# Will this change to a Trainium2 kernel pass its check?

The kernel runs 3 model parts in a row (eva02, sana, gemma270) on the 8 cores of one Trainium2 chip. It is written with Tile and Bass and kept as a source tree under src/, which a build step joins into one file. The check builds it, runs it in the instruction-level simulator with the race detector on, and compares the outputs with a reference. The source before the change passes.

## The change

~~~diff
--- a/src/eva02/attend.py
+++ b/src/eva02/attend.py
@@ -60,6 +60,9 @@
 def run(m, L):
     peaks.whole(m, L, 0, (0, 2))
     peaks.half(m, L, 1, 0, (4, 5))
+    for tile in (2, 3):
+        qkv.project_v(m, L, tile)
+    qkv.keep_v(m, L, 0, m.act)
     qkv.project(m, L, "q", 4, 5, 6, 7)
     qkv.correct(m, L, "q", 1)
     rope.products_beside(m, L, "q", 1, 0)
@@ -70,9 +73,10 @@
         qkv.project_v(m, L, tile)
     peaks.join(m, L, 1)
     peaks.half(m, L, 2, 0, (5, 4))
+    scores(m, L, 1)
     for tile in (6, 7):
         qkv.project_v(m, L, tile)
-    qkv.keep_v(m, L, 1, m.act)
+    qkv.keep_v(m, L, 1, m.dve)
     L.early_free = [L.v_done]
     m.stream.done("e_qkv", L.v_done)
     L.mixT_at = []
@@ -83,7 +87,7 @@
                 peaks.join(m, L, tile + 1)
             if tile + 2 < TILES:
                 peaks.half(m, L, tile + 2, 0)
-        scores(m, L, s + 1)
+            scores(m, L, s + 1)
         if tile == 1:
             rope.combine(m, L, "q", 1, peaks.next_bank(L), m.act)
         values(m, L, s)
--- a/src/eva02/layer.py
+++ b/src/eva02/layer.py
@@ -36,28 +36,27 @@
     qkv.project(m, L, "k", 3)
     norm_in.token_parts(m, L, 0)
     rope.over_std(m, L, 0, dve)
-    norm_in.stats(m, L, 5, 6)
+    norm_in.stats(m, L, 5, 6, 7)
     norm_in.turn_token_parts(m, L, 0, 6, act)
     norm_in.turn(m, L, 5, act)
     rope.tables(m, L, 0, (6, 7), (act, act))
-    cols.turn(7)
     qkv.project(m, L, "k", 4)
     norm_in.turn(m, L, 6, act)
+    qkv.project(m, L, "k", 5)
+    norm_in.turn(m, L, 7, act)
+    norm_in.join(m, L, 1)
+    norm_in.scale(m, L, "v", pool, strided)
     norm_in.weight_sums(m, L, "qk", strided, 7)
     qkv.project(m, L, "q", 0, 1)
+    cols.turn(6)
     norm_in.weight_parts(m, L, "qk", cols, 7)
-    norm_in.stats(m, L, 7)
-    qkv.project(m, L, "k", 5)
-    norm_in.turn(m, L, 7, act)
+    qkv.project(m, L, "k", 6)
     norm_in.turn_weight_parts(m, L, "qk", 7, act)
-    norm_in.join(m, L, 1)
-    norm_in.scale(m, L, "v", pool, strided)
+    norm_in.token_parts(m, L, 1)
+    rope.over_std(m, L, 1, dve)
     qkv.project(m, L, "q", 2, 3)
-    qkv.project(m, L, "k", 6)
     for n in "kq":
         qkv.correct(m, L, n, 0)
-    norm_in.token_parts(m, L, 1)
-    rope.over_std(m, L, 1, dve)
     qkv.project(m, L, "k", 7)
     norm_in.turn_token_parts(m, L, 1, 6, act)
     norm_in.weight_sums(m, L, "v", strided, 7)
@@ -68,15 +67,12 @@
     norm_in.turn_weight_parts(m, L, "v", 1, act)
     rope.products(m, L, "q", 0, 1)
     rope.combine(m, L, "k", 0, 3, act)
+    rope.products(m, L, "k", 1, 2)
     for tile in (0, 1):
         qkv.project_v(m, L, tile)
-    rope.products(m, L, "k", 1, 2)
     rope.combine(m, L, "q", 0, 5, act)
-    for tile in (2, 3):
-        qkv.project_v(m, L, tile)
     rope.combine(m, L, "k", 1, 4, act)
     m.preload("Exp")
-    qkv.keep_v(m, L, 0, act)
 def rest(m, L, cols, rows, with_half, meanwhile):
     clear_old(m, L)
     marks = project.project(m, L, rows)
--- a/src/schedule.py
+++ b/src/schedule.py
@@ -51,19 +51,18 @@
         hello = m.exchange.hello(E.arm_at["k", 1])
         attend.run(m, E)
         m.preload("Silu")
-        m.stream.issue(upto="e_o2")
-        tokens.load_own(m, E)
-        rows.load(m.sp, ROWS)
-        scols.load(m.sp)
-        gcols.load(m.sp)
+        small = [lambda: rows.load(m.sp, ROWS), lambda: scols.load(m.sp), lambda: gcols.load(m.sp), lambda: tokens.load_own(m, E)]
+        for load, upto in zip(small, ("e_gate0", "e_up0", "e_gate1", "e_up1")):
+            m.stream.issue(upto=upto)
+            load()
         m.stream.issue(upto=m.stream.loads[14].name)
         m.sp.wait(hello)
+        load_cache(m, G, "k", E.early_free)
         project.trade(m, E)
         scols.turn(3)
         gcols.turn(4)
         turn_keys = lambda groups, banks, lane=m.act: [cache.turn_keys(m, G, n, bank, lane) for n, bank in zip(groups, banks)]
-        beside_norm = lambda i: i and turn_keys((0, 1, 2, 3), (2, 3, 7, 2))
-        load_cache(m, G, "k", [E.recv_at, *E.early_free])
+        beside_norm = lambda i: turn_keys(*(((0, 1, 2), (4, 5, 6)), ((3, 4, 5), (2, 3, 7)))[i])
         eva02.rest(m, E, cols, rows, lambda half, mark: norm_in.moments(m, S, half, mark), beside_norm)
         load_cache(m, G, "v", [E.recv_at, E.own_free])
         m.stream.issue(upto="s_up0")
@@ -72,9 +71,9 @@
         there = []
         def beside_norm():
             there.append(m.exchange.to_first("y0", y0_all, E.y, E.y_at))
-            turn_keys((4, 5, 6), (6, 0, 1))
+            turn_keys((6, 7), (6, 0))
         def beside_state():
-            turn_keys((7, 8, 9), (4, 5, 6), m.dve)
+            turn_keys((8, 9), (4, 5), m.dve)
             gemma_tables.build(m, G, gcols)
         sana.to_norm(m, S, scols, rows, beside_norm, beside_state)
         m.stream.issue()
~~~

## Review

The diff moves V projections and scores in attend.py, reorders the statistics in layer.py and moves cache loads in schedule.py. What do the lines of src/eva02/attend.py say about banks and scores?

~~~text
$ cat -n src/eva02/attend.py | sed -n '1,80p'
1	from concourse import mybir
2	from src.eva02 import peaks, qkv, rope
3	OP = mybir.AluOpType
4	ACT = mybir.ActivationFunctionType
5	SUMS = 7
6	TILES = 8
7	def scores(m, L, step):
8	    tile, part = divmod(step, 2)
9	    pair = 2 * ((step + 1) % 2)
10	    at = slice(tile * 128, (tile + 1) * 128)
11	    for h in range(2):
12	        m.bank_wait(pair + h)
13	    for j in range(4):
14	        key = (4 * part + j) * 128
15	        for h in range(2):
16	            out = m.psum.bank(pair + h)[:, j * 128 : (j + 1) * 128]
17	            q, k = (L.arm[n][peaks.rows(h), :] for n in "qk")
18	            m.nc.tensor.matmul(out, k[:, key : key + 128], q[:, at], start=j == 0, stop=False, skip_group_check=True)
19	    m.pe.wait(L.row_at[tile])
20	    for h in range(2):
21	        row = L.peaks[peaks.rows(h), at].unsqueeze(1).to_broadcast([64, 4, 128])
22	        inst = m.nc.tensor.matmul(m.psum.bank(pair + h), L.minus[peaks.rows(h), :], row, start=False, stop=True, skip_group_check=True)
23	    m.act.wait(m.pe.mark(inst), L.p_free[step % 3])
24	    src = m.psum.banks(pair, 2).rearrange("p a b -> p (a b)")
25	    mark = m.act.mark(m.nc.scalar.activation(L.p[:, step % 3, :], src, ACT.Exp, bias=m.const["zero"][:, 0:1], scale=0.125))
26	    m.bank_free(mark, pair, pair + 1)
27	    L.p_at[step % 3] = mark
28	def values(m, L, step):
29	    tile, part = divmod(step, 2)
30	    m.pe.wait(L.p_at[step % 3], L.va_at, L.row_at.get(tile + 1) if part else None)
31	    if part == 0:
32	        m.bank_wait(SUMS)
33	    for j in range(4):
34	        for h in range(2):
35	            out = m.psum.bank(SUMS)[:, h * 65 : h * 65 + 65]
36	            at = h * 512 + j * 128
37	            inst = m.nc.tensor.matmul(
38	                out, L.p[:, step % 3, at : at + 128], L.va[:, 4 * part + j, h, 0:65], start=part + j + h == 0, stop=part == 1 and j == 3, skip_group_check=True
39	            )
40	    L.p_free[step % 3] = m.pe.mark(inst)
41	def divide(m, L, tile):
42	    v, dve = m.nc.vector, m.dve
43	    dve.wait(L.p_free[(2 * tile + 1) % 3])
44	    src = m.psum.bank(SUMS, 130).rearrange("p (h e) -> p h e", e=65)
45	    over = L.over[:, tile, :]
46	    dve.wait(dve.mark(v.reciprocal(over, src[:, :, 64])))
47	    out = L.mix[:, tile, :].rearrange("p (h e) -> p h e", h=2)
48	    L.mix_at[tile] = dve.mark(v.tensor_tensor(out, src[:, :, 0:64], over.unsqueeze(2).to_broadcast([128, 2, 64]), OP.mult))
49	    m.bank_free(L.mix_at[tile], SUMS)
50	def turn_mix(m, L, tiles, bank, lane):
51	    m.pe.wait(*(L.mix_at[tile] for tile in tiles))
52	    m.bank_wait(bank)
53	    ps = m.psum.half_words(bank, 128 * len(tiles))
54	    for i, tile in enumerate(tiles):
55	        inst = m.nc.tensor.transpose(ps[:, i * 128 : (i + 1) * 128], L.mix[:, tile, :], m.const["eye"])
56	    lane.wait(m.pe.mark(inst))
57	    copy = m.nc.scalar.copy if lane is m.act else m.nc.vector.tensor_copy
58	    L.mixT_at.append(lane.mark(copy(L.mixT[:, tiles[0] * 128 : tiles[-1] * 128 + 128], ps)))
59	    m.bank_free(L.mixT_at[-1], bank)
60	def run(m, L):
61	    peaks.whole(m, L, 0, (0, 2))
62	    peaks.half(m, L, 1, 0, (4, 5))
63	    qkv.project(m, L, "q", 4, 5, 6, 7)
64	    qkv.correct(m, L, "q", 1)
65	    rope.products_beside(m, L, "q", 1, 0)
66	    peaks.half(m, L, 1, 1, (0, 1))
67	    peaks.move(m, L, 0, 4, True, m.act)
68	    scores(m, L, 0)
69	    for tile in (4, 5):
70	        qkv.project_v(m, L, tile)
71	    peaks.join(m, L, 1)
72	    peaks.half(m, L, 2, 0, (5, 4))
73	    for tile in (6, 7):
74	        qkv.project_v(m, L, tile)
75	    qkv.keep_v(m, L, 1, m.act)
76	    L.early_free = [L.v_done]
77	    m.stream.done("e_qkv", L.v_done)
78	    L.mixT_at = []
79	    for tile in range(TILES):
80	        s = 2 * tile
~~~

The lines show scores using banks 2 and 3 for an even step and banks 0 and 1 for an odd step, and values waiting for L.va_at. The diff also moves qkv.keep_v and project_v. Which banks, tiles and marks do project_v and keep_v of src/eva02/qkv.py use?

~~~text
$ cat -n src/eva02/qkv.py | sed -n '1,80p'
1	from concourse import mybir
2	from src.eva02 import norm_in
3	OP = mybir.AluOpType
4	ACT = mybir.ActivationFunctionType
5	BANKS = {("k", 0): 3, ("k", 1): 4, ("q", 0): 5, ("q", 1): 6}
6	def project(m, L, n, *tiles):
7	    for tile in tiles:
8	        g, i = divmod(tile, 4)
9	        if i == 0:
10	            m.bank_wait(BANKS[n, g])
11	        m.pe.wait(L.xT_at[tile], L.wg_at[n])
12	        out = m.psum.bank(BANKS[n, g])[:, i * 128 : (i + 1) * 128]
13	        for k in range(8):
14	            m.nc.tensor.matmul(out, L.wg[n][:, k, :], L.xT[:, k, tile * 128 : (tile + 1) * 128], start=i + k == 0, stop=False, skip_group_check=True)
15	def correct(m, L, n, g):
16	    m.pe.wait(L.ax_at[g], L.aw_at[n])
17	    at, i = slice(g * 512, (g + 1) * 512), norm_in.NAMES.index(n)
18	    L.raw_at[n, g] = m.pe.mark(m.nc.tensor.matmul(m.psum.bank(BANKS[n, g]), L.aw[:, i, :], L.ax[:, at], start=False, stop=True, skip_group_check=True))
19	def project_v(m, L, tile):
20	    bank, at = 7 - tile // 4, slice(tile * 128, (tile + 1) * 128)
21	    if tile % 4 == 0:
22	        m.bank_wait(bank)
23	    m.pe.wait(L.xT_at[tile], L.wg_at["v"], L.ax_at[tile // 4], L.aw_at["v"])
24	    out = m.psum.bank(bank)[:, (tile % 4) * 128 : (tile % 4 + 1) * 128]
25	    for k in range(8):
26	        m.nc.tensor.matmul(out, L.xT[:, k, at], L.wg["v"][:, k, :], start=k == 0, stop=False)
27	    L.v_done = m.pe.mark(m.nc.tensor.matmul(out, L.ax[:, at], L.aw[:, 2, :], start=False, stop=True))
28	def keep_v(m, L, g, lane):
29	    lane.wait(L.v_done, L.va_ones, L.rstd_at[g])
30	    bank, tiles = 7 - g, range(4 * g, 4 * g + 4)
31	    src = m.psum.bank(bank).rearrange("p (t h e) -> p t h e", t=4, h=2)
32	    if lane is m.act:
33	        for tile in tiles:
34	            out = L.va[:, tile, :, 0:64]
35	            L.va_at = m.act.mark(m.nc.scalar.activation(out, src[:, tile % 4, :, :], ACT.Identity, bias=m.const["zero"][:, 0:1], scale=L.rstd[:, tile : tile + 1]))
36	    else:
37	        over = L.rstd[:, tiles[0] : tiles[-1] + 1].unsqueeze(2).to_broadcast([128, 4, 64])
38	        for h in range(2):
39	            L.va_at = lane.mark(lane.e.tensor_tensor(L.va[:, tiles[0] : tiles[-1] + 1, h, 0:64], src[:, :, h, :], over, OP.mult))
40	    m.bank_free(L.va_at, bank)
~~~

The lines showed that keep_v leaves one L.va_at, so moving the second keep_v to m.dve may drop the wait for the m.act half. The diff also changes src/schedule.py, where loads of the cache and of small columns move. What is the schedule around these loads before the change?

~~~text
$ cat -n src/schedule.py | sed -n '1,80p'
1	from concourse import mybir
2	from src.common import consts, order
3	from src.common.arena import Shelf
4	from src.common.exchange import Exchange
5	from src.common.machine import Machine
6	from src.common.stream import Stream
7	from src.eva02 import attend, layer as eva02, project, tokens
8	from src.eva02.plan import Plan as EvaPlan, loads as eva_loads
9	from src.gemma270 import cache, layer as gemma, tables as gemma_tables
10	from src.gemma270.plan import Plan as GemmaPlan, cols as gemma_cols, load_cache, loads as gemma_loads
11	from src.sana import layer as sana, norm_in
12	from src.sana.plan import Plan as SanaPlan, loads as sana_loads
13	EVA_COLS = [("eva02_g_m", 8), ("eva02_b_m", 8), ("eva02_g_hid", 11), ("eva02_b_hid", 11), ("eva02_b_q", 1), ("eva02_b_k", 1), ("eva02_b_v", 1)]
14	SANA_COLS = [("sana_g_a", 9), ("sana_b_a", 9), ("sana_g_m", 9), ("sana_b_m", 9), ("sana_b_q", 9), ("sana_b_mup", 12)]
15	ROWS = [("eva02_b_gate", 0, 0), ("sana_b_o", 0, 1344), ("eva02_b_up", 32, 0), ("sana_b_mdown", 32, 1344)]
16	ROWS += [("sana_b_k", 64, 0), ("sana_b_v", 64, 1152), ("eva02_b_o", 96, 0), ("eva02_b_down", 96, 1024)]
17	def store(nc, pid, out, sent, own, a=0, b=128):
18	    if a == 0:
19	        nc.sync.dma_start(out=order.blocks(out[:, :])[0], in_=own)
20	    target = out[:, :].rearrange("(p s) d -> p s d", s=8)
21	    source = sent.rearrange("(s p) d -> p s d", s=8)
22	    nc.sync.dma_start(out=target[a:b, 1:8], in_=source[a:b, 1:8], cond=pid == 0)
23	def program(tc, ins, outs):
24	    nc = tc.nc
25	    y0_all = nc.dram_tensor("y0_all", [1024, 1024], outs[0].dtype)[:, :]
26	    y1_all = nc.dram_tensor("y1_all", [1024, 1152], outs[0].dtype)[:, :]
27	    m = Machine(tc, ins)
28	    m.stream, m.exchange = Stream(m), Exchange(m)
29	    m.stream.plan(eva_loads(ins) + sana_loads(ins) + gemma_loads(ins))
30	    E = EvaPlan(m)
31	    S = SanaPlan(m, E.y)
32	    G = GemmaPlan(m, S.y)
33	    shelf = Shelf(m.sbuf, "c", "const")
34	    consts.place(m, shelf)
35	    cols = consts.Columns(m, shelf, "e", EVA_COLS)
36	    scols = consts.Columns(m, shelf, "s", SANA_COLS)
37	    gcols = consts.Columns(m, shelf, "g", gemma_cols())
38	    rows = consts.Rows(m, shelf, 2496)
39	    strided = consts.Strided(m, shelf, "eva02_g_a", "eva02_b_a")
40	    with m.section("eva02"):
41	        consts.load(m, m.act)
42	        tokens.load_all(m, E, lambda: strided.load(m.sp))
43	        consts.build(m)
44	        for x in (cols, scols, gcols):
45	            x.clear()
46	        cols.load(m.sp)
47	        eva02.begin(m, E)
48	        eva02.fill(m, E)
49	        rows.clear()
50	        eva02.projections(m, E, cols, strided)
51	        hello = m.exchange.hello(E.arm_at["k", 1])
52	        attend.run(m, E)
53	        m.preload("Silu")
54	        m.stream.issue(upto="e_o2")
55	        tokens.load_own(m, E)
56	        rows.load(m.sp, ROWS)
57	        scols.load(m.sp)
58	        gcols.load(m.sp)
59	        m.stream.issue(upto=m.stream.loads[14].name)
60	        m.sp.wait(hello)
61	        project.trade(m, E)
62	        scols.turn(3)
63	        gcols.turn(4)
64	        turn_keys = lambda groups, banks, lane=m.act: [cache.turn_keys(m, G, n, bank, lane) for n, bank in zip(groups, banks)]
65	        beside_norm = lambda i: i and turn_keys((0, 1, 2, 3), (2, 3, 7, 2))
66	        load_cache(m, G, "k", [E.recv_at, *E.early_free])
67	        eva02.rest(m, E, cols, rows, lambda half, mark: norm_in.moments(m, S, half, mark), beside_norm)
68	        load_cache(m, G, "v", [E.recv_at, E.own_free])
69	        m.stream.issue(upto="s_up0")
70	    with m.section("sana"):
71	        m.preload("Gelu_apprx_tanh")
72	        there = []
73	        def beside_norm():
74	            there.append(m.exchange.to_first("y0", y0_all, E.y, E.y_at))
75	            turn_keys((4, 5, 6), (6, 0, 1))
76	        def beside_state():
77	            turn_keys((7, 8, 9), (4, 5, 6), m.dve)
78	            gemma_tables.build(m, G, gcols)
79	        sana.to_norm(m, S, scols, rows, beside_norm, beside_state)
80	        m.stream.issue()
~~~

The early cache loads are a further hazard. The over_std call also moved ahead of correct. Which tiles does src/eva02/rope.py write in over_std, tables, products and combine?

~~~text
$ cat -n src/eva02/rope.py | sed -n '1,80p'
1	from concourse import mybir
2	from src.eva02.qkv import BANKS
3	OP = mybir.AluOpType
4	def over_std(m, L, g, lane):
5	    at = slice(g * 4, g * 4 + 4)
6	    lane.wait(L.trig_at, L.rstd_at[g])
7	    over = L.rstd[:, at].unsqueeze(2).unsqueeze(3).to_broadcast([128, 4, 32, 2])
8	    for i in range(2):
9	        dst = L.wide[:, at, i, :].rearrange("p t (d r) -> p t d r", r=2)
10	        L.wide_at[g] = lane.mark(lane.e.tensor_tensor(dst, L.trig[:, i, at, :].unsqueeze(3).to_broadcast([128, 4, 32, 2]), over, OP.mult))
11	def tables(m, L, g, banks, lanes):
12	    m.pe.wait(L.wide_at[g], m.const["eye_at"])
13	    L.tables_at[g] = []
14	    for i, (bank, lane) in enumerate(zip(banks, lanes)):
15	        copy = m.nc.scalar.copy if lane is m.act else m.nc.vector.tensor_copy
16	        m.bank_wait(bank)
17	        for t in range(4):
18	            for h in range(2):
19	                out = m.psum.bank(bank)[64 * h : 64 * h + 64, t * 128 : (t + 1) * 128]
20	                inst = m.nc.tensor.matmul(out, L.wide[:, 4 * g + t, i, :], m.const["eye"], start=True, stop=True)
21	        lane.wait(m.pe.mark(inst))
22	        L.tables_at[g].append(lane.mark(copy(L.trigT[:, i, g * 512 : (g + 1) * 512], m.psum.bank(bank))))
23	        m.bank_free(L.tables_at[g][-1], bank)
24	def products(m, L, n, g, slot):
25	    v, dve = m.nc.vector, m.dve
26	    dve.wait(L.raw_at[n, g], L.tables_at[g], L.turn_free.get(slot))
27	    x = m.psum.bank(BANKS[n, g]).unsqueeze(1).to_broadcast([128, 2, 512])
28	    done = dve.mark(v.tensor_tensor(L.t[:, slot, :, :], x, L.trigT[:, :, g * 512 : (g + 1) * 512], OP.mult))
29	    L.products_at[n, g] = (slot, done)
30	    m.bank_free(done, BANKS[n, g])
31	def products_beside(m, L, n, g, slot):
32	    at, g_ = slice(g * 512, (g + 1) * 512), m.nc.gpsimd
33	    m.act.wait(L.raw_at[n, g])
34	    x = L.x[:, 0, 0:512]
35	    copied = m.act.mark(m.nc.scalar.copy(x, m.psum.bank(BANKS[n, g])))
36	    m.bank_free(copied, BANKS[n, g])
37	    m.pool.wait(copied, L.tables_at[g], L.turn_free.get(slot))
38	    for i in range(2):
39	        done = m.pool.mark(g_.tensor_tensor(L.t[:, slot, i, :], x, L.trigT[:, i, at], OP.mult))
40	    L.products_at[n, g] = (slot, done)
41	def combine(m, L, n, g, bank, lane):
42	    at, t = slice(g * 512, (g + 1) * 512), m.nc.tensor
43	    slot, done = L.products_at[n, g]
44	    m.pe.wait(done, m.const["eye_at"])
45	    m.bank_wait(bank)
46	    t.matmul(m.psum.bank(bank), m.const["eye"], L.t[:, slot, 0, :], start=True, stop=False)
47	    summed = L.turn_free[slot] = m.pe.mark(t.matmul(m.psum.bank(bank), m.const["swap"], L.t[:, slot, 1, :], start=False, stop=True))
48	    lane.wait(summed)
49	    copy = m.nc.scalar.copy if lane is m.act else m.nc.vector.tensor_copy
50	    L.arm_at[n, g] = lane.mark(copy(L.arm[n][:, at], m.psum.bank(bank)))
51	    m.bank_free(L.arm_at[n, g], bank)
~~~

The lines of src/eva02/rope.py showed over_std writing only the group slice of L.wide and combine leaving L.arm_at on the given lane. The scores lines name no wait for L.arm_at, and the call for step 1 moves earlier. Which waits and banks does src/eva02/peaks.py provide?

~~~text
$ cat -n src/eva02/peaks.py | sed -n '1,80p'
1	from concourse import mybir
2	OP = mybir.AluOpType
3	X = mybir.AxisListType.X
4	BANKS = (4, 5, 6)
5	def rows(h):
6	    return slice(64 * h, 64 * h + 64)
7	def next_bank(L):
8	    L.bank_turn = getattr(L, "bank_turn", -1) + 1
9	    return BANKS[L.bank_turn % len(BANKS)]
10	def score(m, L, tile, half, banks):
11	    m.pe.wait(L.arm_at["q", tile // 4], L.arm_at["k", half])
12	    for bank in banks:
13	        m.bank_wait(bank)
14	    for h, bank in enumerate(banks):
15	        q, k = (L.arm[n][rows(h), :] for n in "qk")
16	        inst = m.nc.tensor.matmul(m.psum.bank(bank), q[:, tile * 128 : (tile + 1) * 128], k[:, half * 512 : half * 512 + 512], start=True, stop=True)
17	    L.scored[tile, half] = m.pe.mark(inst)
18	def whole(m, L, tile, pairs):
19	    for half in range(2):
20	        score(m, L, tile, half, [pair + half for pair in pairs])
21	    m.dve.wait(L.filled)
22	    for h, pair in enumerate(pairs):
23	        m.dve.wait(L.scored[tile, 1])
24	        src = m.psum.banks(pair, 2).rearrange("p a b -> p (a b)")
25	        L.rounded[tile] = m.dve.mark(m.nc.vector.tensor_reduce(L.spread[:, tile, 64 * h : 64 * h + 1], src, X, OP.max))
26	        m.bank_free(L.rounded[tile], pair, pair + 1)
27	def half(m, L, tile, half, banks=None):
28	    banks = banks or [next_bank(L), next_bank(L)]
29	    score(m, L, tile, half, banks)
30	    for h, bank in enumerate(banks):
31	        m.dve.wait(L.scored[tile, half])
32	        L.peak_at[tile, half] = m.dve.mark(m.nc.vector.tensor_reduce(L.peak[:, tile, h, half : half + 1], m.psum.bank(bank), X, OP.max))
33	        m.bank_free(L.peak_at[tile, half], bank)
34	def join(m, L, tile):
35	    m.dve.wait(L.peak_at[tile, 1], L.filled)
36	    first, second = L.peak[:, tile, :, 0], L.peak[:, tile, :, 1]
37	    L.rounded[tile] = m.dve.mark(m.nc.vector.tensor_tensor(L.spread[:, tile, 0:128:64], first, second, OP.max))
38	def move(m, L, tile, bank, fresh, lane):
39	    m.pe.wait(L.rounded[tile], L.filled)
40	    if fresh:
41	        m.bank_wait(bank)
42	    out = m.psum.bank(bank)[:, 384:512]
43	    lane.wait(m.pe.mark(m.nc.tensor.matmul(out, L.spread[:, tile, :], m.const["eye"], start=fresh, stop=True, skip_group_check=True)))
44	    copy = m.nc.scalar.copy if lane is m.act else m.nc.vector.tensor_copy
45	    L.row_at[tile] = lane.mark(copy(L.peaks[:, tile * 128 : (tile + 1) * 128], out))
46	    if fresh:
47	        m.bank_free(L.row_at[tile], bank)
~~~

The lines of src/eva02/peaks.py close the ordering of L.arm for scores step 1, because score on the tensor engine waits for L.arm_at of q and of the k half it reads. The next hazard is the earlier load of the key cache without E.recv_at. Where does src/gemma270/plan.py place the cache and which lane issues its load?

~~~text
$ cat -n src/gemma270/plan.py | sed -n '1,80p'
1	import concourse.bass as bass
2	from src.common.arena import BF16, FP32, Shelf
3	from src.common.machine import Batch
4	from src.common.stream import Load, ktiles
5	from src.gemma270 import config as C
6	class Plan:
7	    def __init__(self, m, y1):
8	        self.y1 = y1
9	        s = m.sbuf
10	        self.k = s.place("g_k", [128, C.SEQS, C.TILES, 2, 128], BF16, "early", 0)
11	        self.v = s.place("g_v", [128, C.SEQS, C.TILES, 2, 128], BF16, "early", 17408)
12	        w = Shelf(s, "g", "work", 33792)
13	        self.one_plus = w.put("one_plus", [128, 20], FP32)
14	        self.gain = w.put("gain", [128, 5, 2], FP32)
15	        self.rot = w.put("rot", [128, 2, 5, 2], FP32)
16	        self.xT = w.put("xT", [128, C.KT, 2], FP32)
17	        self.sq = w.put("sq", [128, 80], FP32)
18	        self.rstd = w.put("rstd", [128, 5], FP32)
19	        self.diag = w.put("diag", [128, 6, 16], FP32)
20	        self.tmp = w.put("tmp", [128, 80], FP32)
21	        self.h = w.put("h", [128, C.KT, 2], BF16)
22	        self.xsq = w.put("xsq", [128, C.KT, 10], FP32)
23	        self.qkv = w.put("qkv", [128, 12, 2], FP32)
24	        self.a = w.put("a", [128, 5, 2, 2], FP32)
25	        self.b = w.put("b", [128, 5, 2, 2], FP32)
26	        self.q16 = w.put("q16", [128, 2, 2, 4], BF16)
27	        self.k16 = w.put("k16", [128, 2, 2], BF16)
28	        self.s = w.put("s", [128, 2, C.TILES + 1, 4], FP32)
29	        self.p = w.put("p", [128, 2, C.TILES + 1, 4], BF16)
30	        self.peak = w.put("peak", [128, 8], BF16)
31	        self.diag16 = w.put("diag16", [128, 8], BF16)
32	        self.top = w.put("top", [128, 8], FP32)
33	        self.sums = w.put("sums", [128, 8], FP32)
34	        self.fresh = w.put("fresh", [128, 2, 2, 4], FP32)
35	        self.mix = w.put("mix", [128, 8, 2], BF16)
36	        self.y = w.put("y", [128, C.KT, 2], FP32)
37	        self.xm = w.put("xm", [128, C.KT, 2], FP32)
38	        self.h2 = w.put("h2", [128, C.KT, C.TOKENS], BF16)
39	        self.gelu = w.put("gelu", [128, 2, C.TOKENS], FP32)
40	        self.hid = w.put("hid", [128, 2, C.TOKENS], BF16)
41	        self.part = w.put("part", [128, C.KT, C.TOKENS], FP32)
42	        self.fin = w.put("fin", [128, C.KT, C.TOKENS], FP32)
43	        self.xs = w.put("xs", [128, C.KT, C.TOKENS], FP32)
44	        self.xrow = w.put("xrow", [128, C.D], FP32)
45	        self.rows = w.put("rows", [128, C.D], BF16)
46	        self.all = m.exchange.box("g_all", [128, 8, C.KT, 2], FP32)
47	        self.parts = m.exchange.box("g_parts", [128, 8, C.KT * C.TOKENS], FP32)
48	def cols():
49	    n = lambda x: "gemma270_" + x
50	    return [(n("g_a"), 5), (n("g_a2"), 5), (n("g_m"), 5), (n("g_m2"), 5), (n("g_qn"), 2), (n("g_kn"), 2), (n("cos"), 1), (n("sin"), 1)]
51	def loads(ins):
52	    w = {k: ins["gemma270_w_" + k] for k in ("q", "k", "v", "o", "gate", "up", "down")}
53	    return [
54	        Load("g_q0", [(0, [128, 5, 640], ktiles(w["q"], 0, 640))]),
55	        Load("g_q1k", [(0, [128, 5, 384], ktiles(w["q"], 640, 1024)), (1920, [128, 5, 256], ktiles(w["k"], 0, 256))]),
56	        Load("g_vg", [(0, [128, 5, 256], ktiles(w["v"], 0, 256)), (1280, [128, 5, 256], ktiles(w["gate"], 0, 256))]),
57	        Load("g_o0", [(0, [128, 5, 640], ktiles(w["o"], 0, 640, (0, 640)))]),
58	        Load("g_o1d", [(0, [128, 3, 640], ktiles(w["o"], 0, 640, (640, 1024))), (1920, [128, 2, 640], ktiles(w["down"], 0, 640))]),
59	        Load("g_up", [(0, [128, 5, 256], ktiles(w["up"], 0, 256))]),
60	    ]
61	def load_cache(m, L, which, after):
62	    m.sp.wait(*after)
63	    L.kv_at = getattr(L, "kv_at", {})
64	    for n, dst in ((which, getattr(L, which)),):
65	        for b in range(C.SEQS):
66	            batch = Batch(m.tc, f"cache_{n}{b}")
67	            src = m.ins[f"gemma270_{n}_past"][bass.ds(m.pid + 8 * b, 1), 0, :, :].squeeze(0)
68	            batch.add(m.sp, dst[:, b, :, :, :].rearrange("p t f e -> p t (f e)"), src.rearrange("(t p) e -> p t e", p=128))
69	            L.kv_at[n, b] = batch.all
~~~

The key cache may share bytes with tiles of the first section. Where does src/eva02/plan.py place its tiles?

~~~text
$ cat -n src/eva02/plan.py | sed -n '1,80p'
1	from src.common.arena import BF16, FP32, Shelf
2	from src.eva02 import config as C
3	from src.common.stream import Load, ktiles
4	class Plan:
5	    def __init__(self, m):
6	        s, place = m.sbuf, m.sbuf.place
7	        self.x = place("e_x", [128, 8, C.D], BF16, "early", 0)
8	        self.xT = place("e_xT", [128, C.KT, C.TOKENS], BF16, "early", 16384)
9	        w = Shelf(s, "e", "work")
10	        self.trigT = w.put("trigT", [128, 2, C.TOKENS], BF16)
11	        self.t = w.put("t", [128, 3, 2, 512], BF16)
12	        wg = w.put("wg", [128, 3, C.KT, 128], BF16)
13	        self.wg = {n: wg[:, i, :, :] for i, n in enumerate("qkv")}
14	        self.ax = w.put("ax", [128, C.TOKENS], BF16)
15	        self.aw = w.put("aw", [128, 3, 128], BF16)
16	        self.cw = w.put("cw", [128, 3, 128], BF16)
17	        self.bias = w.put("bias", [128, 3], FP32)
18	        self.arm = {"q": w.put("qa", [128, C.TOKENS], BF16), "k": w.put("ka", [128, C.TOKENS], BF16)}
19	        self.peaks = w.put("peaks", [128, C.TOKENS], BF16)
20	        self.spread = w.put("spread", [128, 8, 128], BF16)
21	        self.minus = w.put("minus", [128, 128], BF16)
22	        self.va = w.put("va", [128, 8, 2, 66], BF16)
23	        self.p = w.put("p", [128, 3, C.TOKENS], BF16)
24	        self.wide = self.p[:, 0, :].rearrange("p (t i d) -> p t i d", t=8, i=2)
25	        self.cx = self.p[:, 2, :].rearrange("p (t n) -> p t n", t=8)
26	        self.peak = w.put("peak", [128, 8, 2, 2], FP32)
27	        self.over = w.put("over", [128, 8, 2], FP32)
28	        self.mix = w.put("mix", [128, 8, 128], BF16)
29	        self.trig = w.put("trig", [128, 2, 8, 32], BF16)
30	        self.xstats = w.put("xstats", [128, 8, 2, 6], FP32)
31	        self.mv = w.put("mv", [128, 8, 2], FP32)
32	        self.rstd = w.put("rstd", [128, 8], FP32)
33	        self.std = w.put("std", [128, 8], FP32)
34	        assert w.at <= 40576, w.at
35	        self.mixT = place("e_mixT", [128, C.TOKENS], BF16, "work", 40576)
36	        self.own = place("e_own", [128, C.D], BF16, "early", 32768)
37	        self.recv = m.exchange.box("e_recv", [128, 8, 128], BF16)
38	        f = Shelf(s, "f", "work")
39	        self.x1 = f.put("x1", [128, C.D], FP32)
40	        self.z = f.put("z", [128, C.D], BF16)
41	        self.zT = [f.put("zT", [128, C.KT, 128], BF16), m.exchange.box("f_zT_peer", [128, C.KT, 128], BF16)]
42	        self.silu = f.put("silu", [128, 2, C.CHUNK], FP32)
43	        self.hid = f.put("hid", [128, 2, C.HID], FP32)
44	        self.zh = f.put("zh", [128, 2, C.HID], BF16)
45	        self.y = f.put("y", [128, C.D], BF16)
46	        self.zhT = f.put("zhT", [128, 2, C.HID_KT, 128], BF16)
47	        self.part = f.put("part", [128, C.D], BF16)
48	        self.stats = [f.put(f"stats{g}", [128, C.HID_CHUNKS, 6], FP32) for g in range(2)]
49	        self.half = f.put("half", [128, 2, 2], FP32)
50	        self.both = f.put("both", [128, 2, 4], FP32)
51	        self.theirs = f.put("theirs", [128, 2, 2], FP32)
52	        self.hrstd = f.put("hrstd", [128, 2], FP32)
53	        self.half_peer = [m.exchange.box(f"f_half_peer{g}", [128, 2], FP32) for g in range(2)]
54	        self.part_peer = m.exchange.box("f_part_peer", [128, C.D], BF16)
55	        self.ffn_shelf = f
56	def loads(ins):
57	    w = {k: ins["eva02_w_" + k] for k in ("q", "k", "v", "o", "gate", "up", "down")}
58	    out = [Load("e_qkv", [])]
59	    for i, (a, b) in enumerate(((0, 3), (3, 6), (6, 8))):
60	        out.append(Load(f"e_o{i}", [(0, [128, b - a, C.D], ktiles(w["o"][a * 128 : b * 128, :], 0, C.D))]))
61	    for c in range(C.HID_CHUNKS):
62	        for n in ("gate", "up"):
63	            out.append(Load(f"e_{n}{c}", [(0, [128, C.KT, C.CHUNK], ktiles(w[n], c * C.CHUNK, (c + 1) * C.CHUNK))]))
64	    for i in range(3):
65	        out.append(Load(f"e_down{i}", [(0, [128, 3, C.D], ktiles(w["down"][i * 384 : (i + 1) * 384, :], 0, C.D))]))
66	    tail = [(0, [128, 1, C.D], ktiles(w["down"][1152:1280, :], 0, C.D)), (C.D, [128, 1, C.D], ktiles(w["down"][C.HID - 128 :, :], 0, C.D))]
67	    out.append(Load("e_down3", tail))
68	    return out
~~~

The lines place g_k at offset 0 of the early area, where e_x starts, and g_v at 17408, while e_xT starts at 16384; products_beside stores into L.x and pool reads it. E.early_free holds L.v_done only. Which waits does src/common/stream.py put on the sync queue ahead of the moved load?

~~~text
$ cat -n src/common/stream.py | sed -n '1,80p'
1	from src.common import arena
2	from src.common.arena import BF16
3	def ktiles(w, a, b, rows=None):
4	    lo, hi = rows or (0, w.shape[0])
5	    return w[lo:hi, a:b].rearrange("(k p) n -> p k n", p=128)
6	class Load:
7	    def __init__(self, name, parts):
8	        self.name, self.parts = name, parts
9	        self.ready = self.freed = self.slot = None
10	        self.after = ()
11	class Stream:
12	    def __init__(self, m):
13	        self.m = m
14	        ring = m.sbuf.place("ring", [128, arena.SLOTS, arena.SLOT_BYTES // 2], BF16, "ring", 0)
15	        self.slots = [ring[:, i, :] for i in range(arena.SLOTS)]
16	        self.sems = [m.tc.alloc_semaphore(f"slot{i}") for i in range(arena.SLOTS)]
17	        self.level = [0] * arena.SLOTS
18	        self.loads, self.issued, self.by_name = [], 0, {}
19	    def plan(self, loads):
20	        for load in loads:
21	            i = len(self.loads)
22	            load.slot = i % arena.SLOTS
23	            self.level[load.slot] += 16 * len(load.parts)
24	            load.ready = (self.sems[load.slot], self.level[load.slot], None)
25	            self.loads.append(load)
26	            self.by_name[load.name] = load
27	    def view(self, load, part):
28	        at, shape, _ = load.parts[part]
29	        n = 1
30	        for d in shape[1:]:
31	            n *= d
32	        flat = self.slots[load.slot][0 : shape[0], at : at + n]
33	        return flat if len(shape) == 2 else flat.rearrange("p (a b) -> p a b", b=shape[2])
34	    def use(self, name, part=0):
35	        load = self.by_name[name]
36	        self.m.pe.wait(load.ready)
37	        return self.view(load, part)
38	    def use_all(self, name, n):
39	        load = self.by_name[name]
40	        self.m.pe.wait(load.ready)
41	        tiles = sum(shape[1] for _, shape, _ in load.parts)
42	        return self.slots[load.slot][:, 0 : tiles * n].rearrange("p (k n) -> p k n", n=n)
43	    def done(self, name, mark):
44	        self.by_name[name].freed = mark
45	    def hold(self, name, *marks):
46	        self.by_name[name].after = marks
47	    def issue(self, upto=None):
48	        lane = self.m.sp
49	        while self.issued < len(self.loads):
50	            i = self.issued
51	            load = self.loads[i]
52	            if i >= arena.SLOTS:
53	                lane.wait(self.loads[i - arena.SLOTS].freed)
54	            lane.wait(*load.after)
55	            for part, (_, _, source) in enumerate(load.parts):
56	                lane.e.dma_start(out=self.view(load, part), in_=source).then_inc(self.sems[load.slot], 16)
57	            self.issued += 1
58	            if load.name == upto:
59	                return
~~~

The lines show issue waiting for freed marks of loads one ring turn earlier and for held marks. The read of L.x by pool thus depends on what else the sync lane waits for. The sync lane waits for hello before the moved load, and the old load waited for E.recv_at. Which marks does src/eva02/project.py wait for and leave in trade and recv_at?

~~~text
$ cat -n src/eva02/project.py | sed -n '1,80p'
1	from concourse import mybir
2	from src.common import dense, turn, warm
3	from src.common.norm import Moments
4	from src.eva02 import config as C
5	OP = mybir.AluOpType
6	def trade(m, L):
7	    L.recv_at = m.exchange.spread("mix", L.recv, L.mixT, L.mixT_at, rearrange="R p (S t) -> S p R t")
8	    warm.keep(m, 6, 6, *L.mixT_at)
9	def project(m, L, rows):
10	    marks = []
11	    views = [m.stream.use(f"e_o{i}") for i in range(3)]
12	    for half in range(2):
13	        cols = slice(half * 512, half * 512 + 512)
14	        bias = rows.row("eva02_b_o", half * 512, half * 512 + 512)
15	        marks.append(dense.group(m, half, 512, lambda k: L.recv[:, k, :], lambda k: views[k // 3][:, k % 3, cols], range(8), bias, lambda k: L.recv_at))
16	    for i in range(3):
17	        m.stream.done(f"e_o{i}", marks[1])
18	    return marks
19	def residual(m, L, marks, meanwhile):
20	    L.mo = Moments(m, L.ffn_shelf, "mo", 2)
21	    m.dve.wait(L.own_at)
22	    for half in range(2):
23	        cols = slice(half * 512, half * 512 + 512)
24	        m.dve.wait(marks[half])
25	        done = m.dve.mark(m.nc.vector.tensor_tensor(L.x1[:, cols], m.psum.bank(half), L.own[:, cols], OP.add))
26	        m.bank_free(done, half)
27	        L.own_free = done
28	        L.mo.piece(half, L.x1[:, cols], done)
29	    L.mo.close(C.EPS)
30	    meanwhile()
31	    warm.keep(m, 7, 2, L.mo.joined)
32	def turn_own(m, L, cols):
33	    m.act.wait(cols.ready)
34	    m.dve.wait(cols.ready)
35	    pieces = [((0, 1, 2, 3), 2, m.act), ((4, 5, 6, 7), 3, m.dve)]
36	    own = turn.normalized(m, L.mo, L.x1, L.z, L.zT[0], pieces, lambda k: cols.col("eva02_g_m", k), lambda k: cols.col("eva02_b_m", k))
37	    peer = m.exchange.to_peer("zT", L.zT[1], L.zT[0], [own[3], own[7]])
38	    L.zT_at = [own, [peer] * C.KT]
~~~

Which waits does hello add, and on which lane, in src/common/exchange.py?

~~~text
$ cat -n src/common/exchange.py | sed -n '1,80p'
1	from concourse.replica_groups import get_cc_xor_peer_info, get_hbm_peer
2	from src.common.arena import FP32, WIDTH
3	ARMS, CORES = 128, 8
4	ENGINES = 8
5	def route_to_first(logical):
6	    peer = get_cc_xor_peer_info(logical, logical % CORES)
7	    mask, kept = peer.peer_dma_mask, 0
8	    for bit in range(16):
9	        if mask >> bit & 1 and kept.bit_count() < ENGINES:
10	            kept |= 1 << bit
11	    assert kept.bit_count() == ENGINES
12	    return peer.peer_pid, peer.peer_routing_id, kept
13	class Exchange:
14	    PAIR_ENGINES = 16
15	    def __init__(self, m):
16	        self.m = m
17	        self.at = 0
18	        self.sent = {}
19	    def box(self, name, shape, dtype):
20	        n = WIDTH[dtype]
21	        for d in shape[1:]:
22	            n *= d
23	        t = self.m.sbuf.place(name, shape, dtype, "mail", self.at)
24	        self.at += -(-n // 32) * 32
25	        return t
26	    def semaphores(self, name):
27	        return self.m.tc.alloc_semaphore(f"{name}_there"), self.m.tc.alloc_semaphore(f"{name}_here")
28	    def spread(self, name, out, in_, after, **pattern):
29	        m = self.m
30	        there, here = self.semaphores(name)
31	        m.pool.wait(*after)
32	        m.nc.gpsimd.remote_dma_broadcast_einops(out, in_, remote_sem=there, local_sem=here, **pattern)
33	        self.sent[name] = (here, m.nc.gpsimd.remote_dma_broadcast_local_sem_inc, None)
34	        return (there, 16, None)
35	    def hello(self, after):
36	        out = self.box("hello", [128, 8, 2], FP32)
37	        return self.spread("hello", out, self.m.const["zero"][:, 0:2], [after], repeat="R p c -> S p R c")
38	    def to_peer(self, name, out, in_, after):
39	        m, g = self.m, self.m.nc.gpsimd
40	        there, here = self.semaphores(name)
41	        m.pool.wait(*after)
42	        for arm in g.switch_core_id(n=ARMS):
43	            peer = get_hbm_peer(arm.pa)
44	            assert peer.peer_dma_mask.bit_count() == self.PAIR_ENGINES
45	            g.remote_dma(out, in_, there, here, peer.peer_pid, peer.peer_routing_id, peer.peer_dma_mask)
46	        self.sent[name] = (here, self.PAIR_ENGINES, None)
47	        return (there, self.PAIR_ENGINES, None)
48	    def to_first(self, name, whole, in_, after):
49	        m, g = self.m, self.m.nc.gpsimd
50	        there, here = self.semaphores(name)
51	        m.pool.wait(*after)
52	        for arm in g.switch_core_id(n=ARMS):
53	            rank = arm.logical % CORES
54	            if rank:
55	                g.remote_dma(whole[rank * 128 : (rank + 1) * 128, :], in_, there, here, *route_to_first(arm.logical))
56	            else:
57	                g.sem_inc(here, ENGINES)
58	        self.sent[name] = (here, ENGINES, None)
59	        m.named.append(whole)
60	        return there
61	    def await_at_first(self, there, whole):
62	        m, s = self.m, self.m.nc.sync
63	        total = (CORES - 1) * ENGINES
64	        s.wait_ge(there, (m.pid == 0) * total)
65	        s.clobber_nop([s.lower_ap(whole)])
66	        m.also[m.sp.mark(s.nop())] = [whole]
67	    def pass_after(self, mark, whole):
68	        m, s = self.m, self.m.nc.sync
69	        m.sp.wait(mark)
70	        s.keepalive_nop([s.lower_ap(whole)])
71	        m.also[m.sp.mark(s.nop())] = [whole]
72	    def settle(self, *arrivals):
73	        self.m.pool.wait(*self.sent.values(), *arrivals)
~~~

The lines of schedule and exchange show hello waiting for L.arm_at of k 1 and being sent from pool, so it may stand ahead of products_beside. How large are the ring and the early area, according to src/common/arena.py?

~~~text
$ cat -n src/common/arena.py | sed -n '1,80p'
1	from concourse import mybir
2	FP32, BF16 = mybir.dt.float32, mybir.dt.bfloat16
3	WIDTH = {FP32: 4, BF16: 2}
4	BASE, END = 16512, 228320
5	SLOT_BYTES, SLOTS = 7168, 15
6	REGIONS = {
7	    "const": 10624,
8	    "ring": SLOT_BYTES * SLOTS,
9	    "early": 34816,
10	    "mail": 15680,
11	}
12	REGIONS["work"] = END - BASE - sum(REGIONS.values())
13	def region_start(name):
14	    at = BASE
15	    for key, size in REGIONS.items():
16	        if key == name:
17	            return at
18	        at += size
19	    raise KeyError(name)
20	class Sbuf:
21	    def __init__(self, nc):
22	        self.nc = nc
23	        self.placed = {}
24	        nc.alloc_sbuf_tensor("slab", [128, END - BASE], mybir.dt.uint8)
25	        assert nc.sbuf_base == END, nc.sbuf_base
26	    def place(self, name, shape, dtype, region, offset):
27	        n = WIDTH[dtype]
28	        for d in shape[1:]:
29	            n *= d
30	        assert offset % 32 == 0 and offset + n <= REGIONS[region], f"{name}: {offset}+{n} > {REGIONS[region]}"
31	        at = region_start(region) + offset
32	        self.placed[name] = self.nc.alloc_sbuf_tensor_at(name, list(shape), dtype, offset=at)[:]
33	        return self.placed[name]
34	    def touched(self, instructions):
35	        aps = [getattr(a, "bass_ap", None) for i in instructions for a in (*i.ins, *i.outs)]
36	        names = {a.tensor.name for a in aps if a is not None}
37	        return [t for t in self.placed.values() if t.tensor.name in names]
38	class Shelf:
39	    def __init__(self, sbuf, prefix, region, offset=0):
40	        self.sbuf, self.prefix, self.region, self.at = sbuf, prefix, region, offset
41	    def put(self, name, shape, dtype):
42	        n = WIDTH[dtype]
43	        for d in shape[1:]:
44	            n *= d
45	        t = self.sbuf.place(f"{self.prefix}_{name}", shape, dtype, self.region, self.at)
46	        self.at += -(-n // 32) * 32
47	        return t
48	class Psum:
49	    def __init__(self, nc):
50	        self.t = nc.alloc_psum_tensor("banks", [128, 8, 512], FP32)
51	        self.free = [None] * 8
52	    def bank(self, b, cols=512):
53	        return self.t[:, b, 0:cols]
54	    def banks(self, b, n):
55	        return self.t[:, b : b + n, :]
56	    def half_words(self, b, cols=1024):
57	        return self.t[:, b, :].bitcast(BF16)[:, 0:cols]
~~~

The lines give a ring of 15 slots, so loads up to index 14 meet no ring wait, and early is 34816 bytes. The read of L.x by pool thus hangs on other sync waits. Which lines of src wait on m.sp, hold a load or use early_free?

~~~text
$ grep -rnE 'sp\.wait|\.hold\(|early_free|m\.pool\.wait|lane\.wait\(self|keepalive|so_far' src
src/sana/mix.py:12:    m.stream.hold("s_up2", L.state_at)
src/schedule.py:60:        m.sp.wait(hello)
src/schedule.py:66:        load_cache(m, G, "k", [E.recv_at, *E.early_free])
src/common/stream.py:53:                lane.wait(self.loads[i - arena.SLOTS].freed)
src/common/machine.py:17:    def so_far(self):
src/common/consts.py:32:    m.pool.wait(c["ones_at"])
src/common/consts.py:49:        lane.wait(self.zeroed)
src/common/consts.py:74:        lane.wait(self.zeroed)
src/common/exchange.py:31:        m.pool.wait(*after)
src/common/exchange.py:41:        m.pool.wait(*after)
src/common/exchange.py:51:        m.pool.wait(*after)
src/common/exchange.py:69:        m.sp.wait(mark)
src/common/exchange.py:70:        s.keepalive_nop([s.lower_ap(whole)])
src/common/exchange.py:73:        self.m.pool.wait(*self.sent.values(), *arrivals)
src/gemma270/rms.py:19:    m.pool.wait(mean)
src/gemma270/plan.py:62:    m.sp.wait(*after)
src/eva02/layer.py:95:    m.stream.hold("s_o0", part_at)
src/eva02/rope.py:37:    m.pool.wait(copied, L.tables_at[g], L.turn_free.get(slot))
src/eva02/attend.py:76:    L.early_free = [L.v_done]
src/eva02/hidden.py:17:    m.pool.wait(summed)
~~~

The grep shows sp.wait in schedule.py line 60 and the load lines, and pool.wait in rope.py line 37. The lines of src/eva02/rope.py show the products_beside mark kept in products_at, which combine reads. Does the check report the unordered store into L.x bytes?

## Verdict

1. The change loads the key cache after E.early_free alone, which is L.v_done, instead of E.recv_at as well.
2. src/gemma270/plan.py line 10 puts g_k at early offset 0, where src/eva02/plan.py line 7 puts e_x. In src/eva02/rope.py lines 34 to 39, pool reads L.x[:, 0, 0:512], which is 512 * 2 = 1024 bytes from offset 0.
3. Before, recv_at came from spread, which pool sends only after waiting for L.mixT_at; those marks follow combine of q 1, which waits for the pool mark of products_beside, so it ordered that read.
4. Now v_done is a tensor-engine mark. project_v tile 4 waits for bank 6, freed by copied on m.act, before the pool read. combine of q 1 waits for the pool mark, but in loop tile 1, after v_done. hello is sent before attend.run. Ring waits begin at load 15 (SLOTS = 15), and zeroed marks precede. The read thus has no order against the load: it should fire as a race.
5. keep_v on m.dve leaves one L.va_at, but p_at[0] on m.act comes after keep_v 0: closed. L.arm for step 1: closed by score, peaks.py line 11.

Forecast: data race.

## The check

~~~text
tile_stack_eva02_sana_gemma270.py: 43 modules, 1976 lines
E   concourse.bass_interp.WorkerRaceCondition: Worker process crashed during simulation: 8 (exit code 1)
E   Worker 8 raised bass_rust.RaceCondition: Single-core race (core 7)
E   WRITE(timed_kernel/g_k_159) without proper synchronization with prior op READ(timed_kernel/e_x_95) which is Pool instruction #39, but this WRITE is only synchronized with Pool instructions through #37. The current op is SDMA packets on HWDGE queue of SP (qSPDynamicHW) engines 0,1,2,3,4,5,6,7,8,9,10,11,12,13,14,15 (#63 on engine 0).
E   Prior Instruction I-821 :  PL TensorTensor out=[dt.bfloat16@timed_kernel/e_t_98_set+512:[[3072, 128], [1, 512]]] in=[dt.bfloat16@timed_kernel/e_x_95_set:[[8192, 128], [1, 512]], dt.bfloat16@timed_kernel/e_trigT_97_set+1536:[[2048, 128], [1, 512]]] op=AluOpType.mult  update:S[pool_count]++1 layer=timed_kernel
E   Current Instruction I-1427 :  SP DMACopy out=[dt.bfloat16@timed_kernel/g_k_159_set:[[8704, 128], [256, 17], [1, 256]], R64[SP_bcreg0_lo:SP_bcreg0_hi]] in=[dt.bfloat16@gemma270_k_past_set:R[SP_tmp_5866][[1024, 32], [32768, 17], [1, 1024]], R64[SP_bcreg0_lo:SP_bcreg0_hi]] queue=qSPDynamicHW mode=Copy oob_is_err=True cce_op=AluOpType.bypass single_packet=False dst_dge_shape=(262144, 4, 512, 17, 1048576, 32, 0, 1) ant_dge_precooked=False  update:S[cache_k0]+=16 layer=timed_kernel
E   Prior READ AP: PhysicalAccessPattern(ap=[[8192, 128], [1, 512]], offset=0, dtype=dt.bfloat16, dynamic_ap_info=None, memref='timed_kernel/e_x_95', memsetref='timed_kernel/e_x_95_set', shape_register=None, bass_ap=None)
E   Current WRITE AP: PhysicalAccessPattern(ap=[[34816, 32], [256, 17], [8704, 4], [1, 256]], offset=0, dtype=dt.bfloat16, dynamic_ap_info=None, memref='timed_kernel/g_k_159', memsetref='timed_kernel/g_k_159_set', shape_register=None, bass_ap=None)
E   Shadow view of prior READ:24
E   Shadow view of current WRITE:825
E   Prior Instruction Traceback:
E     File "test_sim_stack_eva02_sana_gemma270.py", line 1161, in test_tile_stack_eva02_sana_gemma270
E       _rtest()
E     File "test_sim_stack_eva02_sana_gemma270.py", line 867, in test_tile_stack_eva02_sana_gemma270
E       _ret = tile_stack_eva02_sana_gemma270_kernel(tc, ins, outs)
E     File "src/main.py:12, in tile_stack_eva02_sana_gemma270_kernel
E       schedule__program(tc, ins, outs)
E     File "src/schedule.py:52, in schedule__program
E       eva02_attend__run(m, E)
E     File "src/eva02/attend.py:68, in eva02_attend__run
E       eva02_rope__products_beside(m, L, "q", 1, 0)
E     File "src/eva02/rope.py:39, in eva02_rope__products_beside
E       done = m.pool.mark(g_.tensor_tensor(L.t[:, slot, i, :], x, L.trigT[:, i, at], eva02_rope__OP.mult))
E   Current Instruction Traceback:
E     File "test_sim_stack_eva02_sana_gemma270.py", line 1161, in test_tile_stack_eva02_sana_gemma270
E       _rtest()
E     File "test_sim_stack_eva02_sana_gemma270.py", line 867, in test_tile_stack_eva02_sana_gemma270
E       _ret = tile_stack_eva02_sana_gemma270_kernel(tc, ins, outs)
E     File "src/main.py:12, in tile_stack_eva02_sana_gemma270_kernel
E       schedule__program(tc, ins, outs)
E     File "src/schedule.py:60, in schedule__program
E       gemma270_plan__load_cache(m, G, "k", E.early_free)
E     File "src/gemma270/plan.py:68, in gemma270_plan__load_cache
E       batch.add(m.sp, dst[:, b, :, :, :].rearrange("p t f e -> p t (f e)"), src.rearrange("(t p) e -> p t e", p=128))
E     File "src/common/machine.py:34, in add
E       lane.e.dma_start(out=out, in_=in_).then_inc(self.sem, 16)
E   caused by RuntimeError: in instruction I-1427: OpDebugInfo(OpDebugInfoData { op_name: None, tensorizer_id: None, filename: Some("tile_stack_eva02_sana_gemma270.py"), lineno: Some(169), bass_funcname: Some("common_machine__Batch.add"), kernel_name: Some("test_tile_stack_eva02_sana_gemma270:timed_kernel"), 
1 failed
~~~

## Finding the cause

The check reports the race on core 7: the DMA into g_k against the pool read of e_x from src/eva02/rope.py line 39, synchronized with pool only through instruction 37 while the read is instruction 39. Does adding the pool mark to early_free give the load an order behind that read?

The message names a WRITE of g_k by the sync queue (src/schedule.py line 60, load_cache) against a READ of e_x by Pool instruction 39 (src/eva02/rope.py line 39, products_beside, called at src/eva02/attend.py line 68). Both tiles start at offset 0 of the early area. The change calls load_cache with E.early_free in place of [E.recv_at, *E.early_free]; early_free holds L.v_done, a tensor-engine mark. Bank 6 of project_v waits for the copied mark of m.act, which comes before the pool read, and combine of q 1, which waits for the pool mark, follows v_done. hello leaves pool before products_beside, so the load knows pool only through instruction 37.

~~~diff
--- a/src/eva02/attend.py
+++ b/src/eva02/attend.py
@@ -77,7 +77,7 @@
     for tile in (6, 7):
         qkv.project_v(m, L, tile)
     qkv.keep_v(m, L, 1, m.dve)
-    L.early_free = [L.v_done]
+    L.early_free = [L.v_done, L.products_at["q", 1][1]]
     m.stream.done("e_qkv", L.v_done)
     L.mixT_at = []
     for tile in range(TILES):
~~~

The sync lane waits for the second pool product before the first g_k load, so this race should be gone. The load still starts ahead of the trade. The kernel likely passes, since the other hazards that were read are closed; the bank use beside the turned keys remains unread.

~~~text
tile_stack_eva02_sana_gemma270.py: 43 modules, 1976 lines
Relative error of output 0 in the simulator: 4.547e-03
Relative error of output 1 in the simulator: 4.139e-03
Relative error of output 2 in the simulator: 5.466e-03
1 passed
~~~

## Why

The changed src/schedule.py calls load_cache for "k" with E.early_free alone, without E.recv_at. g_k and e_x both start at offset 0 of the early area. In src/eva02/rope.py, line 39, pool reads L.x; early_free held only L.v_done, a tensor-engine mark taken before combine of q 1 waits for the pool product. The check raised RaceCondition on core 7: the g_k write on the SP queue was synchronized with Pool only through instruction 37, while the read of e_x was instruction 39. Adding that product's pool mark to early_free, and nothing else, made the check pass.

In these runs, the g_k load over e_x failed without an order behind pool's read, and held with one: through E.recv_at before the change, through the product's own mark in the version that passed.

Read before the verdict: src/eva02/attend.py:1-80, src/eva02/qkv.py:1-80, src/schedule.py:1-80, src/eva02/rope.py:1-80, src/eva02/peaks.py:1-80, src/gemma270/plan.py:1-80, src/eva02/plan.py:1-80, src/common/stream.py:1-80, src/eva02/project.py:1-80, src/common/exchange.py:1-80, src/common/arena.py:1-80.
